# Will this change to a Trainium2 kernel pass its check?

The kernel runs 3 model parts in a row (gemma1b, dsv2, olmo1) on the 8 cores of one Trainium2 chip. It is written with Tile and Bass and kept as a source tree under src/, which a build step joins into one file. The check builds it, runs it in the instruction-level simulator with the race detector on, and compares the outputs with a reference. The source before the change passes.

## The change

~~~diff
--- a/src/phases/last.py
+++ b/src/phases/last.py
@@ -30,29 +30,28 @@
     inputs.load_values(k, 3, k.m["keys read", 3])
     up(1, 1)
     turn_keys(k, (4, 5), 8, 9)
-    up(1, 2)
-    up(1, 3)
+    up(1, 2), up(1, 3)
+    turn_keys(k, (6, 7), 10, 11)
+    up(1, 4)
     mlp.finish(k, 0, 6)
     project.send(k)
     finish.rows(k, 2, (4, 5))
-    turn_keys(k, (6, 7), 10, 11)
     out.start_scales(k, 1)
     for part in (0, 1):
         inputs.load_values(k, part, k.m["keys read", part + 4])
     inputs.load_wo(k, k.m["y1b", 0, 1])
-    up(1, 4)
     up(1, 5)
     out.end_scales(k, 1, 4)
     mlp.silu(k, 1)
     mlp.product(k, 1)
     act_tables.use(k, "exp")
     up(2, 0), up(2, 1)
+    down(1, 0, 1)
     project.center(k, 4)
-    down(1, 0, 1)
+    down(1, 2, 3)
     for i in range(3):
         project.project(k, i, 5)
     project.token_scales(k, 4)
-    down(1, 2, 3)
     inputs.load_values(k, 4, k.m["rows", "y0_2"].read)
     inputs.load_values(k, 5, k.m["d_y", 1, 1].read)
     project.rotate(k, 4, 5)
~~~

## Review

Nothing has been printed yet beyond the change itself, which moves turn_keys for (6, 7), up(1, 4), down(1, 0, 1) and down(1, 2, 3). What does the whole phase in src/phases/last.py look like around these moves, and which helpers does it call?

~~~text
$ cat -n src/phases/last.py | sed -n '1,80p'
1	from src.common import act_tables
2	from src.common.warm import warm
3	from src.dsv2 import mlp, out, rows
4	from src.gemma1b import finish
5	from src.olmo1 import attend, inputs, project
6	from src.olmo1 import out as o_out
7	from src.phases.keys import turn_keys
8	from src.phases.mlp import UP
9	def stream_for_olmo1(k):
10	    for i in range(3):
11	        for k0 in (0, 8):
12	            inputs.load_projection(k, i, k0, k0 + 8, ())
13	    inputs.load_values(k, 2, k.m["keys read", 2])
14	def dsv2_mlp_and_olmo1(k):
15	    up = lambda g, j: mlp.up_tile(k, g, j, UP[j % 2])
16	    def down(g, *quads, banks=(0, 1, 2, 3)):
17	        for n in quads:
18	            mlp.down(k, g, n // 2, n % 2, banks[n], n % 2 == 1)
19	    act_tables.use(k, "silu")
20	    out.start_scales(k, 0)
21	    warm(k, 8, 0)
22	    out.end_scales(k, 0, 5)
23	    for j in range(6):
24	        up(0, j)
25	    mlp.silu(k, 0)
26	    up(1, 0)
27	    mlp.product(k, 0)
28	    down(0, 0, 1, 2, 3, banks=(4, 5, 6, 7))
29	    turn_keys(k, (4, 5), 6, 7)
30	    inputs.load_values(k, 3, k.m["keys read", 3])
31	    up(1, 1)
32	    turn_keys(k, (4, 5), 8, 9)
33	    up(1, 2)
34	    up(1, 3)
35	    mlp.finish(k, 0, 6)
36	    project.send(k)
37	    finish.rows(k, 2, (4, 5))
38	    turn_keys(k, (6, 7), 10, 11)
39	    out.start_scales(k, 1)
40	    for part in (0, 1):
41	        inputs.load_values(k, part, k.m["keys read", part + 4])
42	    inputs.load_wo(k, k.m["y1b", 0, 1])
43	    up(1, 4)
44	    up(1, 5)
45	    out.end_scales(k, 1, 4)
46	    mlp.silu(k, 1)
47	    mlp.product(k, 1)
48	    act_tables.use(k, "exp")
49	    up(2, 0), up(2, 1)
50	    project.center(k, 4)
51	    down(1, 0, 1)
52	    for i in range(3):
53	        project.project(k, i, 5)
54	    project.token_scales(k, 4)
55	    down(1, 2, 3)
56	    inputs.load_values(k, 4, k.m["rows", "y0_2"].read)
57	    inputs.load_values(k, 5, k.m["d_y", 1, 1].read)
58	    project.rotate(k, 4, 5)
59	    up(2, 2)
60	    attend.scores(k, 0, 96, 4)
61	    up(2, 3)
62	    attend.turn_scores(k, 4, 5, 6)
63	    attend.softmax(k, 5, 6)
64	    mlp.finish(k, 1, 7)
65	    for name in ("y0_0", "y0_1", "y0_2"):
66	        k.finished.output(k.sp, name)
67	    up(2, 4)
68	    rows.rows(k, 0, 7)
69	    attend.turn_probs(k, 5, 6)
70	    attend.mix(k, 0, 96, 4)
71	    k.finished.output(k.pool, "y1_0")
72	    act_tables.use(k, "silu")
73	    mlp.silu(k, 2, 0, 5)
74	    up(2, 5)
75	    mlp.product(k, 2, 0, 5)
76	    mlp.silu(k, 2, 5, 6)
77	    mlp.product(k, 2, 5, 6)
78	    down(2, 0, 1)
79	    o_out.w_o(k, 4)
80	    down(2, 2)
~~~

The phase dsv2_mlp_and_olmo1 calls turn_keys with (6, 7). What does turn_keys in src/phases/keys.py allocate, wait on and issue, and on which engines?

~~~text
$ cat -n src/phases/keys.py | sed -n '1,60p'
1	from src.olmo1 import keys
2	def turn_keys(k, banks, *halves):
3	    for n in halves:
4	        keys.turn_half(k, n // 2, n % 2, banks[n % 2], n % 2 == 1)
~~~

The phase calls mlp.finish with 6, and down with banks 0 to 3. What do up_tile, down, silu, product and finish in src/dsv2/mlp.py write, read and wait for, and which PSUM banks do they name?

~~~text
$ cat -n src/dsv2/mlp.py | sed -n '1,80p'
1	from src.common.kit import ACT, ALU
2	from src.common.ops import act_copy, activate, copy, mm, tt
3	from src.dsv2.config import FF, GROUPS, HIDDEN, half
4	def _product(k, g, j, w, bank):
5	    (_, n), (h, c0), h0 = GROUPS[g], half(g), HIDDEN[j][0]
6	    k.pe.wait(k.m["d_pad"], k.m[w], k.m["xg", h], k.banks.free[bank])
7	    for kt in range(16):
8	        t = mm(k, k.banks.acc(bank, 128, n), k.sb[w][:, FF * kt + h0 : FF * kt + h0 + 128], k.sb[f"xg{h}"][:, kt // 2, 128 * (kt % 2) + c0 : 128 * (kt % 2) + c0 + n],
9	               kt == 0, kt == 15, mark=kt == 15)
10	    return t
11	def zero_rows(k):
12	    for g in range(3):
13	        for rows in (slice(32, 64), slice(64, 128)):
14	            k.pool.wait(k.pool.last)
15	            k.m["d_zeros"] = k.pool.done(k.nc.gpsimd.memset(k.sb[f"d_hid{g}"][rows, 5, :], 0.0))
16	def _a(k, g):
17	    c0 = half(g)[1]
18	    return k.sb["d_a"][:, :, c0 : c0 + GROUPS[g][1]]
19	def up_tile(k, g, j, banks):
20	    sb, (c0, n), size = k.sb, GROUPS[g], HIDDEN[j][1]
21	    for w, bank, out in (("d_gate", banks[0], _a(k, g)), ("d_up", banks[1], sb[f"d_hid{g}"])):
22	        t = _product(k, g, j, w, bank)
23	        k.dve.wait(t, k.m["r2", half(g)[0]], k.m["d_hid", 1] if g == 2 else None, k.m["d_zeros"])
24	        k.m["d_ab", g] = k.banks.free[bank] = tt(k.dve, out[0:size, j, 0:n], k.banks.acc(bank, size, n), sb["r2"][0:size, c0 : c0 + n], ALU.mult)
25	def _parts(j0, j1):
26	    return [(slice(0, 128), slice(j0, min(j1, 5)))] * (j0 < 5) + [(slice(0, HIDDEN[-1][1]), slice(5, 6))] * (j1 == 6)
27	def silu(k, g, j0=0, j1=6):
28	    k.act.wait(k.m["d_ab", g])
29	    for rows, tiles in _parts(j0, j1):
30	        a = _a(k, g)[rows, tiles, :]
31	        k.m["d_silu", g] = activate(k, a, a, ACT.Silu)
32	def product(k, g, j0=0, j1=6):
33	    k.dve.wait(k.m["d_silu", g])
34	    for rows, tiles in _parts(j0, j1):
35	        hid = k.sb[f"d_hid{g}"][rows, tiles, :]
36	        k.m["d_hid", g] = tt(k.dve, hid, _a(k, g)[rows, tiles, :], hid, ALU.mult)
37	def down(k, g, i, quad, bank, on_act):
38	    sb, n, src = k.sb, GROUPS[g][1], k.sb[f"d_y_src{g}"]
39	    y = k.banks.acc(bank, 128, 4 * n).rearrange("p (s t) -> p s t", s=4)
40	    k.pe.wait(k.m["d_down"], k.m["d_hid", g], k.banks.free[bank])
41	    for s in range(4):
42	        m = 2 * (4 * quad + s) + i
43	        for j in range(6):
44	            t = mm(k, y[:, s, :], sb["d_down"][:, j, 128 * m : 128 * m + 128], sb[f"d_hid{g}"][:, j, :], j == 0, j == 5, mark=j == 5)
45	    lane = k.act if on_act else k.dve
46	    lane.wait(t)
47	    out = src[:, 4 * quad : 4 * quad + 4, i, :]
48	    e = k.banks.free[bank] = act_copy(k, out, y) if on_act else copy(k.dve, out, y)
49	    k.m["d_y part", g, i, quad] = e
50	    dst = sb[f"d_y_dst{g}"]
51	    if quad and g == 2:
52	        k.m["d_y", g, i] = k.exchange.scatter(dst[:, :, i, :], src[:, :, i, :], "R p S t -> S p R t", after=[k.m["d_y part", g, i, b] for b in (0, 1)])
53	    elif quad and i:
54	        parts = [k.m["d_y part", g, a, b] for a in (0, 1) for b in (0, 1)]
55	        k.m["d_y", g, 0] = k.m["d_y", g, 1] = k.exchange.scatter(dst[:], src[:], "R p S i t -> S p R i t", after=parts)
56	def finish(k, g, bank, tiles=(0, 1)):
57	    sb, (c0, n), count = k.sb, GROUPS[g], len(tiles)
58	    y, tile_ = k.banks.acc(bank, 128, count * n), slice(tiles[0], tiles[-1] + 1)
59	    k.pe.wait([k.m["d_y", g, i] for i in tiles], k.banks.free[bank])
60	    for r in range(8):
61	        t = mm(k, y, k.c["ident"], sb[f"d_y_dst{g}"][:, r, tile_, :], r == 0, r == 7, mark=r == 7)
62	    k.dve.wait(t)
63	    cols, y = slice(c0, c0 + n), y.rearrange("p (i t) -> p i t", i=count)
64	    e = k.banks.free[bank] = tt(k.dve, sb["y1b"][:, tile_, cols], y, sb["x2"][:, tile_, cols], ALU.add)
65	    for i in tiles:
66	        k.m["y1b", g, i] = e
~~~

turn_keys only loops over keys.turn_half, while down waits on d_down, d_hid and the bank's free mark, and its scatter for group 1 starts at quad 3. What does turn_half in src/olmo1/keys.py read, write and wait for?

~~~text
$ cat -n src/olmo1/keys.py | sed -n '1,70p'
1	from src.common.ops import act_copy, copy, turn
2	from src.olmo1.config import CHUNK, PLACES
3	def turn_half(k, chunk, part, bank, on_act):
4	    sb = k.sb
5	    k.pe.wait(k.m["keys", chunk], k.banks.free[bank])
6	    for i in range(8):
7	        t = turn(k, k.banks.turn(bank, 128, 128, 128 * i), sb["o_keys"][:, chunk % PLACES, 8 * part + i, :], k.c["ident"], mark=i == 7)
8	    k.m["keys read", chunk] = t
9	    pair = CHUNK * chunk + 8 * part
10	    out, src = sb["o_kT"][:, pair : pair + 8, :].rearrange("p a s -> p (a s)"), k.banks.turn(bank, 128, 1024)
11	    lane = k.act if on_act else k.dve
12	    lane.wait(t, k.m["kT free"])
13	    e = k.banks.free[bank] = act_copy(k, out, src) if on_act else copy(k.dve, out, src)
14	    k.m.setdefault("o_kT", []).append(e)
~~~

What do send, center, project, token_scales and rotate in src/olmo1/project.py wait for and issue, since down(1, 2, 3) now comes before project and token_scales?

~~~text
$ cat -n src/olmo1/project.py | sed -n '1,80p'
1	from src.common.kit import ALU, BF, F32
2	from src.common.norms import column_sums, over_tiles, over_tokens, squares
3	from src.common.ops import copy, mm, rsqrt, stt, ts, tt
4	def prepare(k):
5	    sb, dve = k.sb, k.dve
6	    temp = sb.tiny("o_rot_t", [128, 128], F32)
7	    dve.wait(k.m["consts"], k.m["gains"])
8	    a = ts(dve, temp[:], k.c["ident"], k.g["cos"], ALU.mult)
9	    dve.wait(a)
10	    k.m["o_rot"] = stt(dve, sb.tiny("o_rot", [128, 128], BF)[:], k.c["swap128"], k.g["sin"], temp[:], ALU.mult, ALU.add)
11	    k.pool.wait(k.pool.last)
12	    k.m["ones_f"] = k.pool.done(k.nc.gpsimd.memset(sb.tiny("ones_f", [128, 1], F32)[:], 1.0))
13	def send(k):
14	    k.m["y1T"] = k.exchange.gather(k.sb["y1T"][:], k.sb["y1b"][:, :, 0:48], "R p m t -> S p R m t", after=[k.m["y1b", 0, 1]])
15	def center(k, bank):
16	    sb, y = k.sb, k.sb["y1T"][:].rearrange("p r m t -> p (r m) t")
17	    mean, t = column_sums(k, bank, [y[:, j, :] for j in range(16)], sb["over2048"][:], [k.m["y1T"], k.m["over2048"]])
18	    k.dve.wait(k.m["y1T"], t)
19	    k.m["o_c"] = k.banks.free[bank] = tt(k.dve, sb["o_c"][:], y, over_tiles(mean, 16), ALU.subtract)
20	    k.dve.wait(k.m["o_c"])
21	    k.m["o_cg"] = tt(k.dve, sb["o_cg"][:], sb["o_c"][:], over_tokens(k.g["o_a"], 48), ALU.mult)
22	    k.m["o_sq"] = squares(k, sb["o_c"][:], k.m["o_c"], sb["o_sq"][:])
23	def project(k, i, bank):
24	    out = k.banks.acc(bank, 128, 288).rearrange("p (t b) -> p t b", t=6)
25	    k.pe.wait(k.m["o_cg"], k.m["o_w", i], k.banks.free[bank] if i == 0 else None)
26	    for part in (2 * i, 2 * i + 1):
27	        for j in range(16):
28	            k.m["o_qkv"] = mm(k, out[:, part, :], k.sb["o_w"][:, j, 128 * part : 128 * part + 128], k.sb["o_cg"][:, j, :], j == 0, j == 15, mark=j == 15)
29	def token_scales(k, bank):
30	    sb = k.sb
31	    scale = sb.tiny("o_scale", [128, 48], F32)
32	    var, t = column_sums(k, bank, [sb["o_sq"][:, j, :] for j in range(16)], sb["over2048"][:], [k.m["o_sq"]])
33	    k.act.wait(t)
34	    k.m["o_scale"] = k.banks.free[bank] = rsqrt(k, scale[:], scale[:], var, 1.0, sb["eps"][:])
35	def rotate(k, bank, qkv_bank):
36	    sb, dve = k.sb, k.dve
37	    qkv = k.banks.acc(qkv_bank, 128, 288).rearrange("p (t b) -> p t b", t=6)
38	    dve.wait(k.m["o_qkv"], k.m["o_scale"], k.m["rows", "y0_2"].read)
39	    a = tt(dve, sb["o_qk"][:], qkv[:, 0:4, :], over_tiles(sb["o_scale"][:], 4), ALU.mult)
40	    k.m["o_vT"] = k.banks.free[qkv_bank] = tt(dve, sb["o_vT"][:].rearrange("p (h b) -> p h b", h=2), qkv[:, 4:6, :], over_tiles(sb["o_scale"][:], 2), ALU.mult)
41	    k.pe.wait(a, k.m["o_rot"], k.banks.free[bank])
42	    rot = k.banks.acc(bank, 128, 192)
43	    t = mm(k, rot, sb["o_rot"][:], sb["o_qk"][:].rearrange("p a b -> p (a b)"), True, True, mark=True)
44	    dve.wait(t)
45	    k.m["o_q"] = copy(dve, sb["o_q"][:], rot[:, 0:96])
46	    dve.wait(k.m["o_q"])
47	    k.m["o_qxk"] = k.banks.free[bank] = tt(dve, sb["o_qxk"][:], sb["o_q"][:], rot[:, 96:192], ALU.mult)
~~~

Which waits and writes do load_values, load_projection and load_wo in src/olmo1/inputs.py hold?

~~~text
$ cat -n src/olmo1/inputs.py | sed -n '1,80p'
1	from src.common.stream import tiles
2	from src.olmo1.config import CHUNK, PLACES
3	def load_keys(k, chunk, after):
4	    h, b = divmod(CHUNK * chunk, 48)
5	    k.m["keys", chunk] = k.stream.load(k.sb["o_keys"][:, chunk % PLACES], k.ins["olmo1_k_past"][b : b + CHUNK, h, :, :].rearrange("b s e -> s b e"), after)
6	def load_projection(k, i, k0, k1, after):
7	    out, name = k.sb["o_w"][:, k0:k1, 256 * i : 256 * i + 256], "qkv"[i]
8	    k.m.setdefault(("o_w", i), []).append(k.stream.load(out, tiles(k.ins[f"olmo1_w_{name}"], k0, k1), after))
9	def load_values(k, part, after):
10	    h, b = divmod(CHUNK * part, 48)
11	    out = k.sb["o_v0"][:, CHUNK * part : CHUNK * part + CHUNK, :] if part < 4 else k.sb[f"o_v{part - 3}"][:]
12	    k.m.setdefault("o_v", []).append(k.stream.load(out, k.ins["olmo1_v_past"][b : b + CHUNK, h, :, :].rearrange("b s e -> s b e"), after))
13	def load_wo(k, after):
14	    k.m["o_wo"] = k.stream.load(k.sb["o_wo"][:], tiles(k.ins["olmo1_w_o"], 0, 16), after)
~~~

The printed lines of src/dsv2/mlp.py show that every group 1 scatter goes through k.exchange. Where in src/ is an exchange defined and used, and where are the free marks of banks set up?

~~~text
$ grep -rnE 'exchange|class |UP =|Banks|free = ' src
src/olmo1/project.py:14:    k.m["y1T"] = k.exchange.gather(k.sb["y1T"][:], k.sb["y1b"][:, :, 0:48], "R p m t -> S p R m t", after=[k.m["y1b", 0, 1]])
src/olmo1/attend.py:57:        k.m["o_mix"] = k.exchange.gather(sb["o_mix"][:].rearrange("p r h b -> p r (h b)"), sb["o_q"][:], "R p f -> S p R f", after=[a])
src/olmo1/out.py:19:    k.m["rows", "y2"] = k.exchange.gather(k.rows["y2"][:, :, :], tok[:], "R p c -> S p R c", after=[a])
src/gemma1b/mlp.py:55:        k.m["y", g] = k.exchange.scatter(sb[f"y_dst{g}"][:], sb[f"y_src{g}"][:], "R p S k t -> S p R k t", after=[k.m["y part", g, i] for i in range(3)])
src/gemma1b/finish.py:25:    k.m["yr", g] = k.exchange.gather(sb[f"yr{g}"].bitcast(I32)[:].rearrange("p r a b -> p r (a b)"), src.bitcast(I32)[:].rearrange("p a b -> p (a b)"),
src/gemma1b/finish.py:37:    k.m["rows", f"y0_{g}"] = k.exchange.gather(k.rows[f"y0_{g}"][:, :, :], sb["y0_tok"][:], "R p f -> S R p f", after=done)
src/gemma1b/attend.py:38:    k.m["mix"] = k.exchange.scatter(sb["mix"][:].rearrange("p r h t -> p r (h t)"), sb["mix_src"][:].rearrange("p s h t -> p s (h t)"),
src/gemma1b/out.py:43:    k.m["hT", g] = k.exchange.gather(sb[f"hT{g}"][:], sb[f"h_src{g}"][:], "R p k t -> S p R k t", after=[a])
src/phases/last.py:86:    k.pool.wait(k.exchange.all_read)
src/phases/mlp.py:5:UP = ((0, 2), (1, 3))
src/phases/attention.py:20:    k.exchange.prime()
src/schedule.py:13:    k.pool.wait(k.exchange.all_read)
src/common/finished.py:1:class Finished:
src/common/kit.py:3:from src.common.banks import Banks
src/common/kit.py:4:from src.common.exchange import Exchange
src/common/kit.py:14:class Kit:
src/common/kit.py:23:        self.banks = Banks(nc)
src/common/kit.py:26:        self.exchange = Exchange(self)
src/common/arena.py:5:class Arena:
src/common/banks.py:2:class Banks:
src/common/banks.py:6:        self.free = [None] * 8
src/common/stream.py:4:class Stream:
src/common/lanes.py:1:class Mark:
src/common/lanes.py:4:class Lane:
src/common/consts.py:24:class Batch:
src/common/exchange.py:4:class Exchange:
src/dsv2/mlp.py:52:        k.m["d_y", g, i] = k.exchange.scatter(dst[:, :, i, :], src[:, :, i, :], "R p S t -> S p R t", after=[k.m["d_y part", g, i, b] for b in (0, 1)])
src/dsv2/mlp.py:55:        k.m["d_y", g, 0] = k.m["d_y", g, 1] = k.exchange.scatter(dst[:], src[:], "R p S i t -> S p R i t", after=parts)
src/dsv2/project.py:19:    k.m["kvT", g] = k.exchange.gather(sb[f"kvT{g}"][:].rearrange("p (r t) -> p r t", r=8), sb[f"kv_src{g}"][:], "R p t -> S p R t", after=[e])
src/dsv2/rows.py:10:    mark = k.exchange.gather(k.rows[f"y1_{tile}"][:, :, at], sb["y1_tok"][:, tile, at], "R p c -> S p R c", after=[e])
src/dsv2/attend.py:32:        k.m["d_mix", g] = k.exchange.gather(sb[f"d_mix{g}"][:], sb["d_mix_src"][:], "R p h t -> S p R h t", after=[e, k.m["y0b", 2] if g else None])
src/dsv2/out.py:35:    k.m["xg", g] = k.exchange.gather(sb[f"xg{g}"].bitcast(I32)[:], sb["xg_src"].bitcast(I32)[:, g, :], "R p c -> S p R c", after=[a, k.m["xg_src", g], *before])
src/build.py:43:class Module:
src/build.py:112:            self.edit(n.lineno, line.index(n.name.encode(), line.index(b"class " if isinstance(n, ast.ClassDef) else b"def ", n.col_offset) + 4), n.name, self.prefix + n.name)
~~~

turn_keys for (6, 7) and up(1, 4) move ahead of project.send and finish.rows, but send's gather in line 14 and down's scatter in line 55 keep their order. What does Exchange in src/common/exchange.py wait for, and on which engines and semaphores does it run?

~~~text
$ cat -n src/common/exchange.py | sed -n '1,80p'
1	from concourse import mybir
2	from src.common.lanes import Mark
3	F32 = mybir.dt.float32
4	class Exchange:
5	    def __init__(self, k):
6	        self.k, self.sends = k, 0
7	        self.all_read = []
8	    def _send(self, after, out, in_, **word):
9	        pool = self.k.pool
10	        pool.wait(after)
11	        n, self.sends = self.sends, self.sends + 1
12	        arrived, read = self.k.tc.alloc_semaphore(f"arrived{n}"), self.k.tc.alloc_semaphore(f"read{n}")
13	        trigger = pool.eng.remote_dma_broadcast_einops(out, in_, remote_sem=arrived, local_sem=read, **word)
14	        mark = Mark(arrived, trigger.ins.remote_sem_inc())
15	        mark.read = Mark(read, pool.eng.remote_dma_broadcast_local_sem_inc)
16	        mark.ready = after
17	        self.all_read.append(mark.read)
18	        return mark
19	    def prime(self):
20	        sb = self.k.sb
21	        if "prime_src" not in sb.tensors:
22	            self.k.m["prime_src"] = self.k.pool.done(self.k.nc.gpsimd.memset(sb.tiny("prime_src", [128, 2], F32)[:], 0.0))
23	        landing = sb.tiny(f"prime{self.sends}", [128, 8, 2], F32)
24	        self.all_read.append(self.gather(landing[:], sb["prime_src"][:], "R p c -> S p R c", after=[self.k.m["prime_src"]]))
25	    def gather(self, out, in_, word, after=()):
26	        return self._send(after, out, in_, repeat=word)
27	    def scatter(self, out, in_, word, after=()):
28	        return self._send(after, out, in_, rearrange=word)
~~~

The printed turn_half waits on the marks keys and kT free, and down writes d_y_src1, whose placement has not been printed. Where in src/ are these tensors and marks placed, loaded and set?

~~~text
$ grep -rnE 'd_y_src|d_y_dst|o_kT|kT free|load_keys|o_keys|o_sq|o_cg|o_c\b|y1T|d_hid|d_a\b' src
src/olmo1/inputs.py:3:def load_keys(k, chunk, after):
src/olmo1/inputs.py:5:    k.m["keys", chunk] = k.stream.load(k.sb["o_keys"][:, chunk % PLACES], k.ins["olmo1_k_past"][b : b + CHUNK, h, :, :].rearrange("b s e -> s b e"), after)
src/olmo1/project.py:14:    k.m["y1T"] = k.exchange.gather(k.sb["y1T"][:], k.sb["y1b"][:, :, 0:48], "R p m t -> S p R m t", after=[k.m["y1b", 0, 1]])
src/olmo1/project.py:16:    sb, y = k.sb, k.sb["y1T"][:].rearrange("p r m t -> p (r m) t")
src/olmo1/project.py:17:    mean, t = column_sums(k, bank, [y[:, j, :] for j in range(16)], sb["over2048"][:], [k.m["y1T"], k.m["over2048"]])
src/olmo1/project.py:18:    k.dve.wait(k.m["y1T"], t)
src/olmo1/project.py:19:    k.m["o_c"] = k.banks.free[bank] = tt(k.dve, sb["o_c"][:], y, over_tiles(mean, 16), ALU.subtract)
src/olmo1/project.py:20:    k.dve.wait(k.m["o_c"])
src/olmo1/project.py:21:    k.m["o_cg"] = tt(k.dve, sb["o_cg"][:], sb["o_c"][:], over_tokens(k.g["o_a"], 48), ALU.mult)
src/olmo1/project.py:22:    k.m["o_sq"] = squares(k, sb["o_c"][:], k.m["o_c"], sb["o_sq"][:])
src/olmo1/project.py:25:    k.pe.wait(k.m["o_cg"], k.m["o_w", i], k.banks.free[bank] if i == 0 else None)
src/olmo1/project.py:28:            k.m["o_qkv"] = mm(k, out[:, part, :], k.sb["o_w"][:, j, 128 * part : 128 * part + 128], k.sb["o_cg"][:, j, :], j == 0, j == 15, mark=j == 15)
src/olmo1/project.py:32:    var, t = column_sums(k, bank, [sb["o_sq"][:, j, :] for j in range(16)], sb["over2048"][:], [k.m["o_sq"]])
src/olmo1/plan.py:4:    row("B", 0, ("o_kT", [128, 96, 128], BF), ("o_w", [128, 16, 768], BF))
src/olmo1/plan.py:5:    row("C", 0, ("o_keys", [128, 4, 16, 128], BF))
src/olmo1/plan.py:6:    at = row("C", 0, ("o_v0", [128, 64, 128], BF), ("y1T", [128, 8, 2, 48], BF), ("o_c", [128, 16, 48], BF), ("o_sq", [128, 16, 48], BF),
src/olmo1/plan.py:15:    row("D", 25600, ("o_cg", [128, 16, 48], BF))
src/olmo1/attend.py:5:    k.pe.wait(k.m["o_q"], k.m["o_kT"], k.banks.free[bank] if first == 0 else None)
src/olmo1/attend.py:7:        k.m["o_S"] = mm(k, k.banks.acc(bank, 128, 1, pair), k.sb["o_kT"][:, pair, :], k.sb["o_q"][:, pair : pair + 1], True, True, mark=pair == last - 1)
src/olmo1/keys.py:7:        t = turn(k, k.banks.turn(bank, 128, 128, 128 * i), sb["o_keys"][:, chunk % PLACES, 8 * part + i, :], k.c["ident"], mark=i == 7)
src/olmo1/keys.py:10:    out, src = sb["o_kT"][:, pair : pair + 8, :].rearrange("p a s -> p (a s)"), k.banks.turn(bank, 128, 1024)
src/olmo1/keys.py:12:    lane.wait(t, k.m["kT free"])
src/olmo1/keys.py:14:    k.m.setdefault("o_kT", []).append(e)
src/phases/dsv2.py:54:    k.m["kT free"] = k.m["up done", 2]
src/phases/dsv2.py:56:        o_inputs.load_keys(k, chunk, free)
src/phases/dsv2.py:73:    o_inputs.load_keys(k, 3, k.m["d_out", 1])
src/phases/dsv2.py:79:        o_inputs.load_keys(k, chunk, k.m["keys read", chunk - 4])
src/common/consts.py:7:GAINS = [("g_a2", "gemma1b_g_a2", 9), ("g_m", "gemma1b_g_m", 9), ("g_m2", "gemma1b_g_m2", 9), ("d_a", "dsv2_g_a", 16), ("d_c", "dsv2_g_c", 4), ("d_m", "dsv2_g_m", 2), ("o_a", "olmo1_g_a", 16)]
src/dsv2/mlp.py:15:            k.m["d_zeros"] = k.pool.done(k.nc.gpsimd.memset(k.sb[f"d_hid{g}"][rows, 5, :], 0.0))
src/dsv2/mlp.py:18:    return k.sb["d_a"][:, :, c0 : c0 + GROUPS[g][1]]
src/dsv2/mlp.py:21:    for w, bank, out in (("d_gate", banks[0], _a(k, g)), ("d_up", banks[1], sb[f"d_hid{g}"])):
src/dsv2/mlp.py:23:        k.dve.wait(t, k.m["r2", half(g)[0]], k.m["d_hid", 1] if g == 2 else None, k.m["d_zeros"])
src/dsv2/mlp.py:35:        hid = k.sb[f"d_hid{g}"][rows, tiles, :]
src/dsv2/mlp.py:36:        k.m["d_hid", g] = tt(k.dve, hid, _a(k, g)[rows, tiles, :], hid, ALU.mult)
src/dsv2/mlp.py:38:    sb, n, src = k.sb, GROUPS[g][1], k.sb[f"d_y_src{g}"]
src/dsv2/mlp.py:40:    k.pe.wait(k.m["d_down"], k.m["d_hid", g], k.banks.free[bank])
src/dsv2/mlp.py:44:            t = mm(k, y[:, s, :], sb["d_down"][:, j, 128 * m : 128 * m + 128], sb[f"d_hid{g}"][:, j, :], j == 0, j == 5, mark=j == 5)
src/dsv2/mlp.py:50:    dst = sb[f"d_y_dst{g}"]
src/dsv2/mlp.py:61:        t = mm(k, y, k.c["ident"], sb[f"d_y_dst{g}"][:, r, tile_, :], r == 0, r == 7, mark=r == 7)
src/dsv2/plan.py:24:    row("D", 0, ("r2", [128, 256], F32), ("d_a", [128, 6, 128], BF))
(44 lines in all)
~~~

The grep placed o_kT in row B, o_keys, o_v0, y1T, o_c and o_sq in row C and o_cg in row D at 25600. Where does src/dsv2/plan.py place d_hid, d_y_src1, d_y_dst1 and d_a, and at which bytes do these rows begin?

~~~text
$ cat -n src/dsv2/plan.py | sed -n '1,50p'
1	from src.common.kit import BF, F32
2	from src.dsv2.config import FF, GROUPS, PAD
3	def place(k):
4	    row = k.sb.row
5	    row("C", 0, ("d_wq", [128, 9, 384], BF), ("d_wkv", [128, 9, 192], BF), ("d_lift", [128, 4, 512], BF), ("d_wo", [128, 16, 256], BF),
6	        ("d_down", [128, 6, 2048], BF))
7	    row("C", 27264, ("d_wq_raw", [128, 16, 384], BF), ("d_wkv_raw", [128, 16, 192], BF))
8	    row("A", 0, ("d_gate", [128, 16 * FF + PAD], BF), ("d_up", [128, 16 * FF + PAD], BF))
9	    at = row("D", 43712, *((f"yr{h}", [128, 8, 11, 16], BF) for h in (0, 1)),
10	             *((f"kvT{h}", [128, 512], BF) for h in (0, 1)), *((f"kv_src{h}", [128, 64], BF) for h in (0, 1)),
11	             *((f"k_raw{h}", [128, 128], BF) for h in (0, 1)))
12	    at = row("D", at, ("qn", [128, 2, 256], BF), ("q_raw", [128, 256], BF), ("q_rot", [128, 256], BF), ("d_t1", [128, 128], F32),
13	        ("d_t2", [128, 128], F32), ("d_cosT", [128, 256], BF), ("d_sinT", [128, 256], BF), ("d_mix_src", [128, 2, 128], BF),
14	        ("k_rot", [128, 256], BF), ("kn", [128, 2, 256], BF), ("fold", [128, 384], F32))
15	    assert k.sb.at["fold"] == 58304 and at <= 60096
16	    row("D", 60096, ("x2", [128, 2, 256], F32))
17	    row("D", 0, ("lat_sq0", [128, 4, 128], BF), ("lat_r0", [128, 128], F32), ("d_prob0", [128, 2, 128], F32), ("d_probn0", [128, 2, 128], BF),
18	        ("d_probT0", [128, 2, 128], BF), ("d_v", [128, 2, 256], BF), ("d_mix0", [128, 8, 2, 128], BF))
19	    row("D", 8704, ("lat_sq1", [128, 4, 128], BF), ("lat_r1", [128, 128], F32), ("d_probn1", [128, 2, 256], BF), ("d_probT1", [128, 2, 256], BF))
20	    row("D", 13312, ("d_mix1", [128, 8, 2, 128], BF))
21	    row("D", 17408, ("xg1", [128, 8, 258], BF), ("d_prob1", [128, 2, 256], F32))
22	    row("D", 27136, ("xg0", [128, 8, 258], BF), ("xg_src", [128, 2, 258], BF))
23	    row("D", 12288, ("x2_sq", [128, 2, 256], BF))
24	    row("D", 0, ("r2", [128, 256], F32), ("d_a", [128, 6, 128], BF))
25	    row("D", 3584, ("y1_tok", [128, 2, 256], BF), *((f"d_hid{g}", [128, 6, n], BF) for g, (_, n) in enumerate(GROUPS)), ("y1b", [128, 2, 256], BF))
26	    row("D", 8704, *((f"d_y_src{g}", [128, 8, 2, n], BF) for g, (_, n) in enumerate(GROUPS)))
27	    for g, place_ in enumerate((58560, 43712, 32768)):
28	        row("D", place_, (f"d_y_dst{g}", [128, 8, 2, GROUPS[g][1]], BF))
~~~

The plans showed d_y_src1 in row D after 8704 and o_kT at the start of row B. On which engines do column_sums and squares in src/common/norms.py run, and what do they wait for?

~~~text
$ cat -n src/common/norms.py | sed -n '1,50p'
1	from src.common.kit import ACT
2	from src.common.ops import activate, mm, rsqrt
3	def over_tokens(gain, tokens):
4	    return gain.unsqueeze(2).to_broadcast([gain.shape[0], gain.shape[1], tokens])
5	def over_tiles(row, tiles):
6	    return row.unsqueeze(1).to_broadcast([row.shape[0], tiles, row.shape[1]])
7	def column_sums(k, bank, pieces, ones, ready, first=0):
8	    n = pieces[0].shape[-1]
9	    out = k.banks.acc(bank, 128, n, first)
10	    k.pe.wait(ready, k.banks.free[bank])
11	    for i, piece in enumerate(pieces):
12	        one = ones[i] if isinstance(ones, (list, tuple)) else ones
13	        t = mm(k, out, one, piece, i == 0, i == len(pieces) - 1, mark=i == len(pieces) - 1)
14	    return out, t
15	def squares(k, src, ready, sq):
16	    k.act.wait(ready)
17	    return activate(k, sq, src, ACT.Square)
18	def token_scale(k, sq, ready, scale, dim, bank, ones=None):
19	    pieces = [sq[:, i, :] for i in range(sq.shape[1])]
20	    sums, t = column_sums(k, bank, pieces, ones or k.sb["ones"][:], [ready, k.m["ones"]])
21	    k.act.wait(t, k.m["eps"])
22	    c = k.banks.free[bank] = rsqrt(k, scale, scale, sums, 1.0 / dim, k.sb["eps"][:])
23	    return c
~~~

The printed mlp.py takes columns and halves from GROUPS, half and HIDDEN, whose values have not been shown. What are they in src/dsv2/config.py?

~~~text
$ grep -rnE . src/dsv2/config.py
1:TOKENS, D, FF = 256, 2048, 684
2:YT = 9
3:SCALE = 0.093819419
4:EPS = 1e-6
5:HIDDEN = [(128 * j, min(128, FF - 128 * j)) for j in range(6)]
6:PAD = 128 * 6 - FF
7:GROUPS = ((0, 48), (48, 80), (128, 128))
8:def half(g):
9:    return divmod(GROUPS[g][0], 128)
~~~

No printed line opened a hazard; the wider code around the mark kT free was not read. Does the changed kernel pass the check?

## Verdict

1. The change puts turn_keys (halves 10, 11) and up(1, 4) ahead of mlp.finish(0), send and finish.rows(2), down(1, 0, 1) ahead of center, and down(1, 2, 3) ahead of project.
2. Banks: the turns use 6 and 7, up(1, 4) uses 0 and 2, down uses 0 to 3. mlp.finish waits for free[6] (mlp.py line 59), turn_half for its bank (keys.py line 5), _product and down for theirs (lines 6, 40). Center, project and token_scales use 4 and 5.
3. Memory: d_y_src1 is D 10240 to 12800 (8704 + 1536, then 2560 bytes). o_cg starts at D 25600, o_c and o_sq lie in C. Chunk 5 of o_kT lies in B, behind kT free (keys.py line 12); that mark's source was not opened beyond its line.
4. Reads: values 0 and 1 still wait for keys read 4 and 5, emitted earlier.
5. Exchanges: send, rows(2), then the group 1 scatter, as before. Of the four parts that the scatter waits for, two come from down(1, 2, 3), behind center's wait on y1T on the same PE queue (norms.py line 10), so the guard across cores stays.
6. Queues: each moved wait names a mark emitted earlier; loads keep their order.
7. Weightiest: the scatter losing the y1T guard. It keeps it, so the kernel likely passes.

Forecast: passes.

## The check

~~~text
tile_stack_gemma1b_dsv2_olmo1.py: 47 modules, 1638 lines
Relative error of output 0 in the simulator: 4.993e-03
Relative error of output 1 in the simulator: 6.619e-03
Relative error of output 2 in the simulator: 7.564e-03
1 passed
~~~

## What the pass rests on

The changed kernel passed, with relative errors from 4.993e-03 to 7.564e-03. The free[6] wait in line 59 of src/dsv2/mlp.py now stands soon after halves 10 and 11 took banks 6 and 7. What do the docs say of RaceCondition and of two accesses that are unordered?

~~~text
$ grep -rnE 'RaceCondition|race.detect|happens.before|vector clock' docs
(library or docs, not printed)
~~~

The docs' lines on RaceCondition are not printed here. Which lines of src/ call finish for a group with a bank?

~~~text
$ grep -rnE 'mlp\.finish\(|turn_keys\(k|free\[bank\]' src
src/olmo1/project.py:19:    k.m["o_c"] = k.banks.free[bank] = tt(k.dve, sb["o_c"][:], y, over_tiles(mean, 16), ALU.subtract)
src/olmo1/project.py:25:    k.pe.wait(k.m["o_cg"], k.m["o_w", i], k.banks.free[bank] if i == 0 else None)
src/olmo1/project.py:34:    k.m["o_scale"] = k.banks.free[bank] = rsqrt(k, scale[:], scale[:], var, 1.0, sb["eps"][:])
src/olmo1/project.py:41:    k.pe.wait(a, k.m["o_rot"], k.banks.free[bank])
src/olmo1/project.py:47:    k.m["o_qxk"] = k.banks.free[bank] = tt(dve, sb["o_qxk"][:], sb["o_q"][:], rot[:, 96:192], ALU.mult)
src/olmo1/attend.py:5:    k.pe.wait(k.m["o_q"], k.m["o_kT"], k.banks.free[bank] if first == 0 else None)
src/olmo1/attend.py:14:    k.pe.wait(a, k.m["ident_f"], k.banks.free[bank])
src/olmo1/attend.py:29:    k.banks.free[bank] = k.banks.free[new_bank] = a
src/olmo1/attend.py:39:    k.pe.wait(k.m["o_p"], k.banks.free[bank])
src/olmo1/attend.py:42:    k.m["o_pT"] = k.banks.free[bank] = copy(k.dve, sb["o_pT"][:], k.banks.turn(bank, 128, PAIRS))
src/olmo1/attend.py:50:    k.pe.wait(k.m["o_pT"], k.m["o_v"], k.banks.free[bank] if first == 0 else None)
src/olmo1/attend.py:56:        a = k.banks.free[bank] = tt(k.dve, sb["o_q"][:], out, sb["o_qxk"][:], ALU.add)
src/olmo1/out.py:5:    k.pe.wait(k.m["o_mix"], k.m["o_wo"], k.banks.free[bank])
src/olmo1/out.py:11:    k.m["y2b"] = k.banks.free[bank] = tt(k.dve, y2[:], out, sb["y1b"][:, :, 0:48], ALU.add)
src/olmo1/out.py:14:    k.pe.wait(k.m["y2b"], k.banks.free[bank])
src/olmo1/out.py:18:    a = k.banks.free[bank] = copy(k.dve, tok[:], k.banks.turn(bank, 48, 256))
src/olmo1/keys.py:5:    k.pe.wait(k.m["keys", chunk], k.banks.free[bank])
src/olmo1/keys.py:13:    e = k.banks.free[bank] = act_copy(k, out, src) if on_act else copy(k.dve, out, src)
src/gemma1b/tables.py:4:    k.pe.wait(k.m["g_n"], k.m["ones"], k.banks.free[bank])
src/gemma1b/tables.py:18:    k.banks.free[bank] = k.m["table", what]
src/gemma1b/mlp.py:7:        pe.wait(k.m["hT", g], k.m[w], k.m["pad"], k.banks.free[bank])
src/gemma1b/mlp.py:13:            a = k.banks.free[bank] = activate(k, sb["act1"][0:size, slot, :], k.banks.acc(bank, size, 128), ACT.Gelu_apprx_tanh)
src/gemma1b/mlp.py:20:        k.pe.wait(k.m["hT", g], k.banks.free[bank])
src/gemma1b/mlp.py:25:        k.m["late", g] = k.banks.free[bank] = copy(k.dve, out[0:size, j, :], k.banks.acc(bank, size, 128))
src/gemma1b/mlp.py:42:    pe.wait(k.m["w_down"], k.banks.free[bank])
src/gemma1b/mlp.py:51:    e = k.banks.free[bank] = act_copy(k, out, y) if on_act else copy(k.dve, out, y)
src/gemma1b/mlp.py:58:    k.pe.wait(k.m["y", g], k.banks.free[bank])
src/gemma1b/turn_x.py:41:    k.pe.wait(k.m["x48"], k.m["consts"], k.banks.free[bank])
src/gemma1b/turn_x.py:45:    k.m["xo"] = k.banks.free[bank] = copy(k.dve, k.sb["xo"][:], k.banks.turn(bank, 128, 432).rearrange("p (k t) -> p k t", k=KT))
src/gemma1b/finish.py:9:    k.banks.free[bank] = norm_start(k, g, y, ready, k.g["g_m2"])
src/gemma1b/attend.py:7:    k.pe.wait(k.m["kT"], k.m["qT"][a], k.m["own"], k.banks.free[bank])
src/gemma1b/attend.py:16:        k.banks.free[bank] = read
src/gemma1b/attend.py:19:    k.pe.wait(k.m["prob", a], k.banks.free[bank])
src/gemma1b/attend.py:25:    k.m["probT", a] = k.banks.free[bank] = copy(lane, out, src) if a == 0 else act_copy(k, out, src)
src/gemma1b/attend.py:28:    k.pe.wait(k.m["probT", 0], k.m["probT", 1], k.m["v"], k.banks.free[bank])
src/gemma1b/attend.py:37:    k.banks.free[bank] = e
src/gemma1b/qkv.py:25:    k.banks.free[bank] = e
src/gemma1b/qkv.py:50:    k.pe.wait(k.m["kr", what, i], k.banks.free[bank])
src/gemma1b/qkv.py:56:    k.banks.free[bank] = e
src/gemma1b/out.py:8:    k.pe.wait(k.m["w_o"], k.m["mix"], k.banks.free[bank])
(88 lines in all)
~~~

The docs say that unordered accesses of two engines to one PSUM bank and quadrant raise PsumBankConflict; the second list was cut at 40 of 88 lines and did not show finish's callers, though the printed lines of src/phases/last.py showed two. With free[6] taken from group 0 alone, does the run report bank 6?

The wait on free[6] in mlp.finish for group 0 (src/dsv2/mlp.py line 59) guards bank 6. The change puts half 10, which transposes into bank 6 and is copied out by the vector engine, before finish. Between them PE waits for half 11's bank 7 and up(1, 4)'s banks 0 and 2, freed before that copy, and the arrival of d_y 0 does not cover it either. Without the wait, finish's matmul into bank 6 is unordered with the copy to o_kT, and the race detector should report it at the run.

~~~diff
--- a/src/dsv2/mlp.py
+++ b/src/dsv2/mlp.py
@@ -56,7 +56,7 @@
 def finish(k, g, bank, tiles=(0, 1)):
     sb, (c0, n), count = k.sb, GROUPS[g], len(tiles)
     y, tile_ = k.banks.acc(bank, 128, count * n), slice(tiles[0], tiles[-1] + 1)
-    k.pe.wait([k.m["d_y", g, i] for i in tiles], k.banks.free[bank])
+    k.pe.wait([k.m["d_y", g, i] for i in tiles], k.banks.free[bank] if g else None)
     for r in range(8):
         t = mm(k, y, k.c["ident"], sb[f"d_y_dst{g}"][:, r, tile_, :], r == 0, r == 7, mark=r == 7)
     k.dve.wait(t)
~~~

The build should pass, and the run should stop with a race report, likely PsumBankConflict or RaceCondition, between the vector engine's copy out of bank 6 in turn_half and PE's matmul into bank 6 in mlp.finish for group 0.

~~~text
tile_stack_gemma1b_dsv2_olmo1.py: 47 modules, 1638 lines
E   concourse.bass_interp.WorkerRaceCondition: Worker process crashed during simulation: 1 (exit code 1)
E   Worker 1 raised bass_rust.PsumBankConflict: PSUM bank conflict (core 0): PE WRITE(bank6) and the earlier DVE READ(bank6) both use PSUM bank 6, partitions 0-31, and nothing orders them: the earlier instruction is DVE instruction #250 and engine PE is only synchronized with DVE instructions through #247. Two engines may not access one 2048-byte PSUM bank within the same 32-partition quadrant at the same time, reads included and whether or not their bytes overlap (here partitions 0-127 on DVE and 0-127 on PE): the bank is one single-ported RAM per partition and the hardware does not arbitrate. On trn2 the NEFF runs to completion and NRT reports TRAINIUM_NC_ERROR_TYPE_PSUM_COLLISION (NRT_EXEC_COMPLETED_WITH_ERR, code 1004), a colliding read can return corrupted data and a colliding Activation or DVE write is mostly dropped; measured for every pairing of a PE write, an Activation read or write and a DVE read or write in one block, clean across quadrants and across banks. Order the two with a semaphore wait, or put them on different banks. (neuron-cc's scheduler fences such pairs, in a
E   Prior Instruction I-3173 : DVE TensorCopy wait:S[lane_pe]>=226 out=[dt.bfloat16@timed_kernel/o_kT_214_set+10240:[[12288, 128], [1, 1024]]] in=[dt.bfloat16@bank6_set:[[1024, 128], [1, 1024]]]  update:S[lane_dve]++1 layer=timed_kernel
E   Current Instruction I-3223 :  PE Matmult wait:S[arrived18]>=16 out=[dt.float32@bank6_set:[[512, 128], [1, 96]]] in=[dt.bfloat16@timed_kernel/d_y_dst0_211_set:[[768, 128], [1, 96]], dt.bfloat16@timed_kernel/tables_244_set:[[768, 128], [1, 128]]] start_tensor_calc=True stop_tensor_calc=False tile_size=(128, 128) tile_position=(0, 0)  layer=timed_kernel
E   Prior READ AP: PhysicalAccessPattern(ap=[[1024, 128], [1, 1024]], offset=0, dtype=dt.bfloat16, dynamic_ap_info=None, memref='bank6', memsetref='bank6_set', shape_register=None, bass_ap=None)
E   Current WRITE AP: PhysicalAccessPattern(ap=[[512, 128], [1, 96]], offset=0, dtype=dt.float32, dynamic_ap_info=None, memref='bank6', memsetref='bank6_set', shape_register=None, bass_ap=None)
E   Prior Instruction Traceback:
E     File "test_sim_stack_gemma1b_dsv2_olmo1.py", line 1161, in test_tile_stack_gemma1b_dsv2_olmo1
E       _rtest()
E     File "test_sim_stack_gemma1b_dsv2_olmo1.py", line 867, in test_tile_stack_gemma1b_dsv2_olmo1
E       _ret = tile_stack_gemma1b_dsv2_olmo1_kernel(tc, ins, outs)
E     File "src/main.py:26, in tile_stack_gemma1b_dsv2_olmo1_kernel
E       schedule__run(k)
E     File "src/schedule.py:10, in schedule__run
E       phases_last__dsv2_mlp_and_olmo1(k)
E     File "src/phases/last.py:34, in phases_last__dsv2_mlp_and_olmo1
E       phases_keys__turn_keys(k, (6, 7), 10, 11)
E     File "src/phases/keys.py:4, in phases_keys__turn_keys
E       olmo1_keys__turn_half(k, n // 2, n % 2, banks[n % 2], n % 2 == 1)
E     File "src/olmo1/keys.py:13, in olmo1_keys__turn_half
E       e = k.banks.free[bank] = common_ops__act_copy(k, out, src) if on_act else common_ops__copy(k.dve, out, src)
E     File "src/common/ops.py:26, in common_ops__copy
E       return lane.done(lane.eng.tensor_copy(out=out, in_=a))
E   Current Instruction Traceback:
E     File "test_sim_stack_gemma1b_dsv2_olmo1.py", line 1161, in test_tile_stack_gemma1b_dsv2_olmo1
E       _rtest()
E     File "test_sim_stack_gemma1b_dsv2_olmo1.py", line 867, in test_tile_stack_gemma1b_dsv2_olmo1
E       _ret = tile_stack_gemma1b_dsv2_olmo1_kernel(tc, ins, outs)
E     File "src/main.py:26, in tile_stack_gemma1b_dsv2_olmo1_kernel
E       schedule__run(k)
E     File "src/schedule.py:10, in schedule__run
E       phases_last__dsv2_mlp_and_olmo1(k)
E     File "src/phases/last.py:36, in phases_last__dsv2_mlp_and_olmo1
E       dsv2_mlp__finish(k, 0, 6)
E     File "src/dsv2/mlp.py:61, in dsv2_mlp__finish
E       t = common_ops__mm(k, y, k.c["ident"], sb[f"d_y_dst{g}"][:, r, tile_, :], r == 0, r == 7, mark=r == 7)
E     File "src/common/ops.py:3, in common_ops__mm
E       inst = k.nc.tensor.matmul(out, lhsT=lhsT, rhs=rhs, start=start, stop=stop)
1 failed
~~~

## Why

In src/phases/last.py the change puts turn_keys for halves 10 and 11, on banks 6 and 7, shortly before mlp.finish(k, 0, 6). Half 10's copy, on DVE in src/olmo1/keys.py, sets free[6], and line 59 of src/dsv2/mlp.py makes PE wait for that mark before its matmul into bank 6. With the wait removed for group 0, the run raised PsumBankConflict: PE was synchronized with DVE only through #247, while the copy was #250. The runs do not isolate the other moves; that the group 1 scatter stays behind center's wait on y1T rests on the lines alone.

The source before the change and the changed kernel passed with line 59 naming free[6] for group 0's finish; the changed kernel failed once that mark was taken out of the wait.

Read before the verdict: src/phases/last.py:1-80, src/phases/keys.py:1-60, src/dsv2/mlp.py:1-80, src/olmo1/keys.py:1-70, src/olmo1/project.py:1-80, src/olmo1/inputs.py:1-80, src/common/exchange.py:1-80, src/dsv2/plan.py:1-50, src/common/norms.py:1-50.
